# Will this change to a Trainium2 kernel pass its check?

The kernel runs 3 model parts in a row (pe, gru, lumina) on the 8 cores of one Trainium2 chip. It is written with Tile and Bass and kept as a source tree under src/, which a build step joins into one file. The check builds it, runs it in the instruction-level simulator with the race detector on, and compares the outputs with a reference. The source before the change passes.

## The change

~~~diff
--- a/src/pe/front.py
+++ b/src/pe/front.py
@@ -3,9 +3,9 @@
 from src.lumina import load as l_load
 from src.pe import attention, ln_a, load, proj, qkv
 from src.pe import config as c
-PE = """H12 T0 H2 c0 c1 T1 c2 c3 c4 c5 B K0 T2 Q0 T3 V0 T4 T5 K1 k0 T6 Q1 q0 T7 V1 k1 T8 q1 T9 K2 k2
+PE = """H12 T0 H3 T1 H2 B K0 T2 Q0 T3 V0 c0 c1 T4 c2 c3 c4 c5 T5 K1 k0 T6 Q1 q0 T7 V1 k1 T8 q1 T9 K2 k2
         P0 Q2 P1 V2 P2 V3 q2 P3 V4 P4 h1 P5 h1"""
-ACT = "D0 D1 T0 T1 W c0 c1 T2 c2 c3 B K0 T3 c4 c5 Q0 V0 T4 T5 K1 T6 Q1 T7 V1 T8 T9 K2 Q2 V2 V3 V4"
+ACT = "T0 W T1 B K0 T2 Q0 D0 T3 V0 c0 c1 D1 T4 c2 c3 c4 c5 T5 K1 T6 Q1 T7 V1 T8 T9 K2 Q2 V2 V3 V4"
 DVE = """S0 G0 S1 N0 G1 S2 N1 A W G2 S3 N2 G3 S4 N3 G4 S5 N4 G5 S6 N5 G6 S7 N6 G7 S8 N7 G8 S9 N8 G9 k0 q0 N9 k1 q1 k2
          M0 M1 M2 M3 q2 M4 M5"""
 UNIT = {"K": lambda g: 2 * g, "Q": lambda g: 2 * g + 1}
--- a/src/pe/load.py
+++ b/src/pe/load.py
@@ -4,14 +4,17 @@
 VECS = (("pe_g_m", 0, 8), ("pe_b_m", 8, 8), ("pe_b_up", 16, 32))
 BC = ("pe_ls_a", "pe_b_o", "pe_ls_m", "pe_b_down")
 def first(nc, t, ins, stream):
-    k = {}
-    act, sp = nc.scalar, nc.sync
+    k = {"w": [], "cs": []}
+    sp, pool = nc.sync, nc.gpsimd
     x = ins["pe_x"].rearrange("(n p) d -> p n d", p=128)
+    weights = {0: (1, "pe_w_k"), 1: (0, "pe_w_q"), 2: (2, "pe_w_v")}
     for i in range(c.TILES):
         k["x", i] = stream.load(sp, t["x"][:, i, :], x[:, i, :])
-    k["w"] = [stream.load(act, t["wraw"][:, m, :, :], ins[name].rearrange("(p j) n -> p j n", j=8)) for m, name in ((1, "pe_w_k"), (0, "pe_w_q"), (2, "pe_w_v"))]
-    k["cs"] = [x for j, name in enumerate(("pe_cos", "pe_sin")) for x in rope.load(stream, act, ins[name], t["csrow"], j, ((0, 4), (512, 4), (1024, 2)))]
-    pool = nc.gpsimd
+        if i in weights:
+            m, name = weights[i]
+            k["w"].append(stream.load(sp, t["wraw"][:, m, :, :], ins[name].rearrange("(p j) n -> p j n", j=8)))
+        if i in (3, 4):
+            k["cs"] += rope.load(stream, sp, ins[("pe_cos", "pe_sin")[i - 3]], t["csrow"], i - 3, ((0, 4), (512, 4), (1024, 2)))
     k["gb"] = [stream.load(pool, t["gb_a"][:, j, :], ins[name].rearrange("(p j) -> p j", j=8)) for j, name in enumerate(("pe_g_a", "pe_b_a"))]
     k["bqk"] = [stream.load(pool, t["bqk"][:, j : j + 1], ins[name].rearrange("(p o) -> p o", o=1)) for j, name in enumerate(("pe_b_q", "pe_b_k"))]
     k["bv"] = stream.load(pool, t["bvraw"][:, :], ins["pe_b_v"][:].partition_broadcast(1))
--- a/src/pe/qkv.py
+++ b/src/pe/qkv.py
@@ -22,18 +22,19 @@
 def table_block(nc, a, t, k, s, x):
     j, at, w, tile = block(x)
     s.cd.wait(nc.tensor, 2 * j + 2)
+    s.cs.wait(nc.tensor, x - 3)
+    s.vv.wait(nc.tensor, 1 if x == 2 else 0)
     for n in range(w):
-        last = rope.transpose(nc, t["csdup"], j, tile + n, w, n, k.ident, a.bank(2 + x, 128 * w))
+        last = rope.transpose(nc, t["csdup"], j, tile + n, w, n, k.ident, a.bank(4 + x % 4, 128 * w))
     s.ct.up(last)
 def store_block(nc, a, t, s, x):
     j, at, w, _ = block(x)
     s.ct.wait(nc.scalar, x + 1)
-    s.cs.up(nc.scalar.copy(t[("cosT", "sinT")[j]][:, at : at + 128 * w], a.bank(2 + x, 128 * w)))
+    s.cs.up(nc.scalar.copy(t[("cosT", "sinT")[j]][:, at : at + 128 * w], a.bank(4 + x % 4, 128 * w)))
 def project(nc, a, t, s, m):
     col, at, n, _ = unit(m)
     s.ws.wait(nc.tensor, 8)
     s.ht.wait(nc.tensor, (at + n) // 128)
-    s.cs.wait(nc.tensor, m % 2 + 1)
     s.qb.wait(nc.tensor, m - 1)
     ps = a.bank(2 + m % 2, n)
     for ch in range(c.K):
@@ -66,7 +67,7 @@
     s.ws.wait(nc.tensor, 8)
     s.ht.wait(nc.tensor, 2 * v + 2)
     s.be.wait(nc.tensor, 3)
-    s.cs.wait(nc.tensor, v % 2 + 5)
+    s.cs.wait(nc.tensor, 4 if v else 0)
     s.vv.wait(nc.tensor, v - 1)
     for i in range(2):
         ps = a.bank(6 + v % 2, 128, at=128 * i)
~~~

## Review

The diff reorders the PE, ACT lists in src/pe/front.py, moves weight and cos/sin loads from the scalar queue to sync, and moves table banks to 4 + x % 4. The question is what each list token dispatches to, and which semaphores the front phase declares.

~~~text
$ cat -n src/pe/front.py | sed -n '1,80p'
1	from src.common.sems import sems
2	from src.common.warm import warm
3	from src.lumina import load as l_load
4	from src.pe import attention, ln_a, load, proj, qkv
5	from src.pe import config as c
6	PE = """H12 T0 H2 c0 c1 T1 c2 c3 c4 c5 B K0 T2 Q0 T3 V0 T4 T5 K1 k0 T6 Q1 q0 T7 V1 k1 T8 q1 T9 K2 k2
7	        P0 Q2 P1 V2 P2 V3 q2 P3 V4 P4 h1 P5 h1"""
8	ACT = "D0 D1 T0 T1 W c0 c1 T2 c2 c3 B K0 T3 c4 c5 Q0 V0 T4 T5 K1 T6 Q1 T7 V1 T8 T9 K2 Q2 V2 V3 V4"
9	DVE = """S0 G0 S1 N0 G1 S2 N1 A W G2 S3 N2 G3 S4 N3 G4 S5 N4 G5 S6 N5 G6 S7 N6 G7 S8 N7 G8 S9 N8 G9 k0 q0 N9 k1 q1 k2
10	         M0 M1 M2 M3 q2 M4 M5"""
11	UNIT = {"K": lambda g: 2 * g, "Q": lambda g: 2 * g + 1}
12	def steps(order):
13	    for step in order.split():
14	        yield step[0], int(step[1:] or 0)
15	def section(tc, a, t, k, ins, stream):
16	    nc = tc.nc
17	    s = sems(tc, "pf", "vt vec bm be ws st ag ve rs hr tr ht cd ct cs pj qb rt t1 qc ro fr pv vv s mx nm nt st2 ex po ln rc nd pp wo fin")
18	    done = {}
19	    a.used.clear()
20	    with tc.tile_critical(name="pe_front", done=done):
21	        tk = load.first(nc, t, ins, stream)
22	        nc.scalar.preload_act_table_set("natural_log_exp_and_others")
23	        tk |= load.second(nc, t, ins, stream, tk)
24	        for i in range(c.TILES):
25	            ln_a.rstd(nc, t, k, s, i)
26	        qkv.frame(nc, t, s)
27	        for op, i in steps(PE):
28	            if op == "T":
29	                ln_a.transpose(nc, a, t, k, s, i)
30	            elif op == "B":
31	                ln_a.biases(nc, a, t, s, stream, tk)
32	            elif op in "Hh":
33	                s.vv.wait(nc.tensor, 5 if op == "h" else 0)
34	                warm(nc, a, t, i, 6 if op == "h" else 1)
35	            elif op == "c":
36	                qkv.table_block(nc, a, t, k, s, i)
37	            elif op == "P":
38	                attention.score_pair(nc, a, t, s, i)
39	            elif op == "V":
40	                qkv.values(nc, a, t, s, i)
41	            elif op in "KQ":
42	                qkv.project(nc, a, t, s, UNIT[op](i))
43	            else:
44	                qkv.rotate(nc, a, t, k, s, UNIT[op.upper()](i))
45	        for op, i in steps(ACT):
46	            if op == "D":
47	                qkv.duplicate(nc, t, s, stream, tk, i)
48	            elif op == "W":
49	                ln_a.scale_weights(nc, t, s, stream, tk, nc.scalar, range(3))
50	            elif op == "T":
51	                ln_a.evacuate(nc, a, t, s, i)
52	            elif op == "B":
53	                ln_a.store_biases(nc, a, t, s, stream, tk)
54	            elif op == "c":
55	                qkv.store_block(nc, a, t, s, i)
56	            elif op == "V":
57	                qkv.store_values(nc, a, t, s, i)
58	            else:
59	                qkv.add_bias(nc, a, t, s, UNIT[op](i))
60	        for op, i in steps(DVE):
61	            if op == "S":
62	                ln_a.stats(nc, t, s, stream, tk, i)
63	            elif op == "G":
64	                ln_a.aggregate(nc, t, s, i)
65	            elif op == "N":
66	                ln_a.normalize(nc, t, s, i)
67	            elif op == "M":
68	                attention.max_pair(nc, a, t, s, i)
69	            elif op == "A":
70	                ln_a.gain(nc, t, s, stream, tk)
71	            elif op == "W":
72	                ln_a.scale_weights(nc, t, s, stream, tk, nc.vector, range(3, 8))
73	            else:
74	                qkv.combine(nc, a, t, s, UNIT[op.upper()](i))
75	        attention.programs(nc, a, t, k, s)
76	        s.vv.wait(nc.sync, 5)
77	        s.ro.wait(nc.sync, 12)
78	        tk["w_down"] = load.down(nc, t, ins, stream, 1)
79	        tk |= l_load.modulation(nc, t, ins, stream)
80	        proj.fold_scale(nc, t, s, stream, tk)
~~~

Lines 27 to 59 map the tokens of the PE and ACT lists: c is table_block and store_block, H and h call warm with 1 or 6, D is duplicate. From the changed H2 and H3 tokens and the hunk in src/pe/qkv.py, the question is which banks and counts table_block, project, values, rotate and the stores use, and what orders them.

~~~text
$ cat -n src/pe/qkv.py | sed -n '1,80p'
1	from concourse import mybir
2	from src.common import rope
3	from src.pe import config as c
4	AF = mybir.ActivationFunctionType
5	ALU = mybir.AluOpType
6	def unit(m):
7	    at, n = c.GROUPS[m // 2]
8	    return (0 if m % 2 else 1), at, n, ("QA", "QB") if m % 2 else ("KA", "KB")
9	def frame(nc, t, s):
10	    s.rs.wait(nc.gpsimd, c.TILES)
11	    jobs = [(name, slice(half, half + 64), 0.0) for name, half in (("QA", 64), ("QB", 0), ("KA", 64), ("KB", 0))]
12	    for name, rows, value in jobs + [("KA", slice(64, 65), 1.0), ("KB", slice(0, 1), 1.0)]:
13	        s.fr.wait(nc.gpsimd, s.fr.n)
14	        s.fr.up(nc.gpsimd.memset(t[name][rows, :], value))
15	def duplicate(nc, t, s, stream, tk, j):
16	    for ticket in tk["cs"][3 * j : 3 * j + 3]:
17	        stream.need(nc.scalar, ticket)
18	    for h in range(2):
19	        s.cd.up(rope.duplicate(nc, t["csrow"], t["csdup"], c.TILES, j, h))
20	def block(x):
21	    return x // 3, *((0, 4, 0), (512, 4, 4), (1024, 2, 8))[x % 3]
22	def table_block(nc, a, t, k, s, x):
23	    j, at, w, tile = block(x)
24	    s.cd.wait(nc.tensor, 2 * j + 2)
25	    for n in range(w):
26	        last = rope.transpose(nc, t["csdup"], j, tile + n, w, n, k.ident, a.bank(2 + x, 128 * w))
27	    s.ct.up(last)
28	def store_block(nc, a, t, s, x):
29	    j, at, w, _ = block(x)
30	    s.ct.wait(nc.scalar, x + 1)
31	    s.cs.up(nc.scalar.copy(t[("cosT", "sinT")[j]][:, at : at + 128 * w], a.bank(2 + x, 128 * w)))
32	def project(nc, a, t, s, m):
33	    col, at, n, _ = unit(m)
34	    s.ws.wait(nc.tensor, 8)
35	    s.ht.wait(nc.tensor, (at + n) // 128)
36	    s.cs.wait(nc.tensor, m % 2 + 1)
37	    s.qb.wait(nc.tensor, m - 1)
38	    ps = a.bank(2 + m % 2, n)
39	    for ch in range(c.K):
40	        last = nc.tensor.matmul(ps, lhsT=t["wqkv"][:, col, ch, :], rhs=t["hT"][:, ch, at : at + n], start=ch == 0, stop=ch == c.K - 1)
41	    s.pj.up(last)
42	def add_bias(nc, a, t, s, m):
43	    col, at, n, _ = unit(m)
44	    s.be.wait(nc.scalar, 2)
45	    s.pj.wait(nc.scalar, m + 1)
46	    s.qb.up(nc.scalar.activation(t["qk0"][:, col, at : at + n], a.bank(2 + m % 2, n), AF.Identity, bias=t["beff"][:, col : col + 1]))
47	def rotate(nc, a, t, k, s, m):
48	    col, at, n, _ = unit(m)
49	    s.qb.wait(nc.tensor, m + 1)
50	    s.cs.wait(nc.tensor, 6)
51	    s.t1.wait(nc.tensor, m - 1)
52	    s.rt.up(nc.tensor.matmul(a.bank(4 + m % 2, n), lhsT=k.rot, rhs=t["qk0"][:, col, at : at + n], start=True, stop=True))
53	def combine(nc, a, t, s, m):
54	    col, at, n, names = unit(m)
55	    cols = slice(at, at + n)
56	    q, tmp = t["qk0"][:, col, cols], t["rope_tmp"][:, m % 2, 0:n]
57	    s.cs.wait(nc.vector, 6)
58	    s.rt.wait(nc.vector, m + 1)
59	    s.t1.up(nc.vector.tensor_tensor(out=tmp, in0=a.bank(4 + m % 2, n), in1=t["sinT"][:, cols], op=ALU.mult))
60	    s.qc.up(nc.vector.tensor_tensor(out=q, in0=q, in1=t["cosT"][:, cols], op=ALU.mult))
61	    s.qc.wait(nc.vector, m + 1)
62	    for h, name in enumerate(names):
63	        rows = slice(64 * h, 64 * h + 64)
64	        s.ro.up(nc.vector.tensor_tensor(out=t[name][rows, cols], in0=q[rows], in1=tmp[rows], op=ALU.add))
65	def values(nc, a, t, s, v):
66	    s.ws.wait(nc.tensor, 8)
67	    s.ht.wait(nc.tensor, 2 * v + 2)
68	    s.be.wait(nc.tensor, 3)
69	    s.cs.wait(nc.tensor, v % 2 + 5)
70	    s.vv.wait(nc.tensor, v - 1)
71	    for i in range(2):
72	        ps = a.bank(6 + v % 2, 128, at=128 * i)
73	        for ch in range(c.K):
74	            nc.tensor.matmul(ps, lhsT=t["hT"][:, ch, 128 * (2 * v + i) : 128 * (2 * v + i) + 128], rhs=t["wqkv"][:, 2, ch, :], start=ch == 0, stop=False)
75	        last = nc.tensor.matmul(ps, lhsT=t["ones"][0:1, :], rhs=t["bvrow"][:, :], start=False, stop=True)
76	    s.pv.up(last)
77	def store_values(nc, a, t, s, v):
78	    s.pv.wait(nc.scalar, v + 1)
79	    out = t["V"][:, 2 * v : 2 * v + 2, :].rearrange("p n (x d) -> p n x d", x=3)[:, :, 0::2, :]
80	    s.vv.up(nc.scalar.copy(out, a.bank(6 + v % 2, 256).rearrange("p (n x d) -> p n x d", n=2, x=2)))
~~~

Blocks c0 to c5 move to banks 4, 5, 6, 7, 4, 5. Lines 50 and 57 leave rotate and combine with cs 6; at line 69 the diff gives values cs 4, but V0 no cs wait; project loses its cs wait for banks 2 and 3. The hazards are a leftover owner of banks 4 to 7 or 2 and 3, order cycles between PE and ACT, and moved loads. From the B and T tokens, which banks do biases and transpose use?

~~~text
$ cat -n src/pe/ln_a.py | sed -n '1,80p'
1	from concourse import mybir
2	from src.common import norm
3	from src.pe import config as c
4	AF = mybir.ActivationFunctionType
5	ALU = mybir.AluOpType
6	def gain(nc, t, s, stream, tk):
7	    stream.need(nc.vector, tk["gb"][0])
8	    s.vec.up(nc.vector.tensor_copy(t["gain"][:, :], t["gb_a"][:, 0, :]))
9	def biases(nc, a, t, s, stream, tk):
10	    pe = nc.tensor
11	    for ticket in [tk["gb"][1]] + tk["w"] + [tk["bv"]]:
12	        stream.need(pe, ticket)
13	    s.ht.wait(pe, 2)
14	    b_a = t["gb_a"][:, 1, :]
15	    for m in range(2):
16	        for ch in range(c.K):
17	            pe.matmul(a.bank(1, 1, at=m), lhsT=t["wraw"][:, m, ch, :], rhs=b_a[:, ch : ch + 1], start=ch == 0, stop=ch == c.K - 1)
18	    row = a.bank(1, 128, rows=slice(0, 1), at=64)
19	    for ch in range(c.K):
20	        pe.matmul(row, lhsT=b_a[:, ch : ch + 1], rhs=t["wraw"][:, 2, ch, :], start=ch == 0, stop=False)
21	    s.bm.up(pe.matmul(row, lhsT=t["ones"][0:1, 0:1], rhs=t["bvraw"][:, :], start=False, stop=True))
22	def store_biases(nc, a, t, s, stream, tk):
23	    for ticket in tk["bqk"]:
24	        stream.need(nc.scalar, ticket)
25	    s.bm.wait(nc.scalar, 1)
26	    for m in range(2):
27	        s.be.up(nc.scalar.activation(t["beff"][:, m : m + 1], a.bank(1, 1, at=m), AF.Identity, bias=t["bqk"][:, m : m + 1]))
28	    s.be.up(nc.scalar.copy(t["bvrow"][:, :], a.bank(1, 128, rows=slice(0, 1), at=64)))
29	def scale_weights(nc, t, s, stream, tk, eng, chunks):
30	    s.vec.wait(eng, 1)
31	    for ticket in tk["w"]:
32	        stream.need(eng, ticket)
33	    for ch in chunks:
34	        out, w, g = t["wqkv"][:, :, ch, :], t["wraw"][:, :, ch, :], t["gain"][:, ch : ch + 1]
35	        if eng is nc.scalar:
36	            s.ws.up(eng.activation(out, w, AF.Copy, scale=g))
37	        else:
38	            s.ws.up(eng.tensor_scalar(out, w, g, None, ALU.mult))
39	def stats(nc, t, s, stream, tk, i):
40	    stream.need(nc.vector, tk["x", i])
41	    raw = t["raw"][:, i % 2, :]
42	    for j in range(2):
43	        s.st.up(nc.vector.bn_stats(out=raw[:, 6 * j : 6 * j + 6], in_=t["x"][:, i, 512 * j : 512 * j + 512]))
44	def aggregate(nc, t, s, i):
45	    s.st.wait(nc.vector, 2 * i + 2)
46	    s.ag.up(nc.vector.bn_aggr(out=t["mv"][:, i, :], in_=t["raw"][:, i % 2, :]))
47	def rstd(nc, t, k, s, i):
48	    s.ag.wait(nc.gpsimd, i + 1)
49	    s.rs.up(norm.rstd(nc, t["mv"][:, i, 1:2], t["rs"][:, i : i + 1], k.mhalf[:, 0:1], c.EPS, s.ve))
50	def normalize(nc, t, s, i):
51	    s.rs.wait(nc.vector, i + 1)
52	    s.tr.wait(nc.vector, i - 2)
53	    s.hr.up(norm.normalize(nc, t[f"hrow{i % 3}"][:, :], t["x"][:, i, :], t["mv"][:, i, 0:1], t["rs"][:, i : i + 1]))
54	def transpose(nc, a, t, k, s, i):
55	    s.hr.wait(nc.tensor, i + 1)
56	    s.ht.wait(nc.tensor, i - 1)
57	    s.be.wait(nc.tensor, 3 if i == 3 else 0)
58	    ps, h = a.bank_bf(i % 2), t[f"hrow{i % 3}"]
59	    for ch in range(c.K):
60	        last = nc.tensor.transpose(ps[:, 128 * ch : 128 * ch + 128], h[:, ch :: c.K], k.ident)
61	    s.tr.up(last)
62	def evacuate(nc, a, t, s, i):
63	    s.tr.wait(nc.scalar, i + 1)
64	    ps = a.bank_bf(i % 2).rearrange("p (c r) -> p c r", c=c.K)
65	    s.ht.up(nc.scalar.copy(t["hT"][:, :, 128 * i : 128 * i + 128], ps))
~~~

Lines 17, 18 and 58 show biases in bank 1 and transpose i in bank i % 2; T1 fills bank 1, and evacuate reads it on nc.scalar. The new list puts H2 after T1, and line 34 of src/pe/front.py passes 1. From the warm import there, the question is what warm writes, where, and whether it waits for the read of T1.

~~~text
$ cat -n src/common/warm.py | sed -n '1,30p'
1	def warm(nc, a, t, n, bank=7, times=4):
2	    ones = t["ones"][:, :].unsqueeze(1).broadcast_to([128, times, 128])
3	    for _ in range(n):
4	        last = nc.tensor.matmul(a.bank(bank, 128 * times).rearrange("p (n c) -> p n c", n=times), lhsT=t["ones"][:, :], rhs=ones, start=True, stop=True)
5	    return last
~~~

The placement of banks decides the hazard of H2 after T1. From the calls a.bank and a.bank_bf in src/pe/ln_a.py and src/pe/qkv.py, the question is where these are defined, so that bank 1 and the half-precision bank 1 can be compared as memory.

~~~text
$ grep -rnE 'def bank|def bank_bf|used' src
src/pe/front.py:19:    a.used.clear()
src/pe/back.py:8:    a.used.clear()
src/common/arena.py:9:    def __init__(self, used):
src/common/arena.py:11:        self.used = used
src/common/arena.py:13:        self.used.add(name)
src/common/arena.py:22:        self.used = set()
src/common/arena.py:23:        self.t = Tensors(self.used)
src/common/arena.py:34:    def bank(self, i, cols=BANK, rows=slice(0, 128), at=0):
src/common/arena.py:37:        self.used.add(i // 2)
src/common/arena.py:39:    def bank_bf(self, i, cols=2 * BANK, rows=slice(0, 128), at=0):
src/common/arena.py:48:        names = [n for n in self.used if n not in but]
~~~

Lines 1 to 5 of src/common/warm.py show nc.tensor matmuls into the passed bank, with no wait and no increment; bank is at line 34 and bank_bf at line 39 of src/common/arena.py. From those lines, the question is whether bank 1 and bank_bf 1 are the same PSUM bytes, and whether the arena adds any ordering.

~~~text
$ cat -n src/common/arena.py | sed -n '1,60p'
1	from concourse import mybir
2	BF = mybir.dt.bfloat16
3	F32 = mybir.dt.float32
4	SIZE = {BF: 2, F32: 4}
5	REGIONS = {"A": (0, 65536), "B": (65536, 65536), "C": (131072, 16384), "D": (147456, 65344)}
6	TOTAL = 212800
7	BANK = 512
8	class Tensors(dict):
9	    def __init__(self, used):
10	        super().__init__()
11	        self.used = used
12	    def __getitem__(self, name):
13	        self.used.add(name)
14	        return super().__getitem__(name)
15	class Arena:
16	    def __init__(self, nc):
17	        self.nc = nc
18	        base = -(-nc.sbuf_base // 32) * 32
19	        self.slab = nc.alloc_sbuf_tensor("arena_slab", [128, TOTAL], mybir.dt.uint8)
20	        self.base = base
21	        self.pairs = [nc.alloc_psum_tensor(f"banks{2 * i}{2 * i + 1}", [128, 2 * BANK], F32) for i in range(4)]
22	        self.used = set()
23	        self.t = Tensors(self.used)
24	    def place(self, plan):
25	        for name, (region, offset, shape, dtype) in plan.items():
26	            start, room = REGIONS[region]
27	            size = SIZE[dtype]
28	            for n in shape[1:]:
29	                size *= n
30	            assert offset % 32 == 0 and offset + size <= room, (name, offset, size, room)
31	            assert name not in self.t, name
32	            self.t[name] = self.nc.alloc_sbuf_tensor_at(name, list(shape), dtype, offset=self.base + start + offset)
33	        return self.t
34	    def bank(self, i, cols=BANK, rows=slice(0, 128), at=0):
35	        start = BANK * (i % 2) + at
36	        assert start + cols <= 2 * BANK
37	        self.used.add(i // 2)
38	        return self.pairs[i // 2][rows, start : start + cols]
39	    def bank_bf(self, i, cols=2 * BANK, rows=slice(0, 128), at=0):
40	        return self.bank(i, cols // 2, rows, at // 2).bitcast(BF)
41	    def whole(self, *names):
42	        out = []
43	        for n in names:
44	            x = self.pairs[n] if isinstance(n, int) else dict.__getitem__(self.t, n)
45	            out.append(x[tuple(slice(None) for _ in x.shape)])
46	        return out
47	    def touched(self, *but):
48	        names = [n for n in self.used if n not in but]
49	        return self.whole(*sorted(names, key=str))
~~~

Lines 34 to 40 make bank_bf 1 a bitcast of bank 1, columns 512 to 1023 of pair 0, and add no wait; H2 writes all 512 columns of it. From the sems import in src/pe/front.py, the question is whether wait with 0 on line 33 there gives an instruction or any ordering.

~~~text
$ cat -n src/common/sems.py | sed -n '1,50p'
1	class Sem:
2	    def __init__(self, tc, name):
3	        self.sem = tc.alloc_semaphore(name)
4	        self.n = 0
5	        self.seen = {}
6	    def up(self, inst, by=1):
7	        inst.then_inc(self.sem, by)
8	        self.n += by
9	        return self.n
10	    def wait(self, engine, value):
11	        key = str(engine.engine)
12	        if value > self.seen.get(key, 0):
13	            engine.wait_ge(self.sem, value)
14	            self.seen[key] = value
15	def sems(tc, prefix, names):
16	    space = type("Sems", (), {})()
17	    for name in names.split():
18	        setattr(space, name, Sem(tc, f"{prefix}_{name}"))
19	    return space
~~~

Lines 10 to 14 emit no wait for 0, so line 33 of src/pe/front.py orders nothing before H2. The moved loads remain an open hazard: the diff gives sync three weights and two tables. From stream.load and stream.need, the question is where the stream counts DMA completions per queue and what a need waits for.

~~~text
$ grep -rnE 'class Stream|def load|def need|stream = |wait_ge|then_inc|dma_start\(' src/common
src/common/stream.py:2:class Stream:
src/common/stream.py:7:    def load(self, queue, out, in_):
src/common/stream.py:14:            queue.wait_ge(sem, 16 * turn)
src/common/stream.py:15:        queue.dma_start(out=out, in_=in_).then_inc(sem, 16)
src/common/stream.py:18:    def need(self, engine, ticket):
src/common/stream.py:22:            engine.wait_ge(sem, value)
src/common/rope.py:3:def load(stream, queue, source, csrow, j, blocks):
src/common/sems.py:7:        inst.then_inc(self.sem, by)
src/common/sems.py:13:            engine.wait_ge(self.sem, value)
~~~

The result pointed to src/common/stream.py: line 14 has a wait on the queue before line 15 starts the DMA, and need waits at line 22. The question is whether that wait at line 14 can block sync, and whether increments of two queues can meet one need.

~~~text
$ cat -n src/common/stream.py | sed -n '1,30p'
1	DEPTH = 12
2	class Stream:
3	    def __init__(self, tc):
4	        self.tc = tc
5	        self.rings = {}
6	        self.seen = {}
7	    def load(self, queue, out, in_):
8	        key = str(queue.engine)
9	        if key not in self.rings:
10	            self.rings[key] = [0, [self.tc.alloc_semaphore(f"load_{key.split('.')[-1]}_{i}") for i in range(DEPTH)]]
11	        ring = self.rings[key]
12	        turn, sem = ring[0] // DEPTH, ring[1][ring[0] % DEPTH]
13	        if turn:
14	            queue.wait_ge(sem, 16 * turn)
15	        queue.dma_start(out=out, in_=in_).then_inc(sem, 16)
16	        ring[0] += 1
17	        return sem, 16 * (turn + 1)
18	    def need(self, engine, ticket):
19	        sem, value = ticket
20	        key = (str(engine.engine), sem.num)
21	        if value > self.seen.get(key, 0):
22	            engine.wait_ge(sem, value)
23	            self.seen[key] = value
~~~

Lines 10 to 17 give each queue its own rings, and line 14 waits for an earlier load of the same queue, so moved loads of sync wait on DMAs alone and tickets stay distinct. From the D and c tokens and the import in src/pe/qkv.py, the question is which engine rope.duplicate uses, and whether it orders csdup before rope.transpose.

~~~text
$ cat -n src/common/rope.py | sed -n '1,40p'
1	from concourse import mybir
2	ALU = mybir.AluOpType
3	def load(stream, queue, source, csrow, j, blocks):
4	    tickets, tile = [], 0
5	    for at, w in blocks:
6	        src = source[at : at + 128 * w, :].rearrange("(p n) d -> p n d", n=w)
7	        tickets.append(stream.load(queue, csrow[:, j, tile : tile + w, :], src))
8	        tile += w
9	    return tickets
10	def duplicate(nc, csrow, out, n, j, h):
11	    dst = out[:, j, :, 64 * h : 64 * h + 64].rearrange("p n (i two) -> p n i two", two=2)
12	    return nc.scalar.copy(dst, csrow[:, j, :, :].unsqueeze(3).broadcast_to([128, n, 32, 2]))
13	def transpose(nc, dup, j, tile, w, n, ident, ps):
14	    return nc.tensor.matmul(ps[:, n :: w] if w > 1 else ps, lhsT=dup[:, j, tile, :], rhs=ident, start=True, stop=True, skip_group_check=True)
~~~

Lines 10 to 14 show csdup copied on nc.scalar and read by nc.tensor, which cd on line 24 of src/pe/qkv.py orders. The heaviest hazard is H2 writing bank 1 while evacuate reads T1. The question is how the simulator sources describe a race on PSUM, since that sets the verdict's name.

~~~text
$ grep -rnE '(race.*(psum|PSUM))|((psum|PSUM).*race)|[Rr]ace.?(detect|condition)' lib/concourse
(library or docs, not printed)
~~~

The first 40 of 183 lines, mostly lib/concourse/bass.py, timeline_sim.py and sliced_timeline_sim.py, show detection on by default and do not show how PSUM races are described; that stays open. From unit in src/pe/qkv.py, the question is the size of each group, because the ht counts of K0, K1 and K2 decide whether PE and ACT can block.

~~~text
$ grep -rnE '^(GROUPS|TILES|K) *=|GROUPS|^[A-Z, ]*TILES.*=' src/pe/config.py
2:TILES = ROWS // 128
3:K = D // 128
9:GROUPS = ((0, 256), (256, 512), (768, 512))
~~~

GROUPS gives ht counts 256/128 = 2, 768/128 = 6 and 1280/128 = 10 for K0, K1 and K2; T1, T5 and T9 stand before them on both lists, so no block shows there. The bank 1 hazard fires: H2 follows T1 on PE without a wait for ht 2. The open point is which name the check gives. What does the check report for the changed kernel?

## Verdict

1. The change moves weight and table loads to sync, tables to banks 4 to 7, and the two-matmul warm-up H2 from before T1 to after it.
2. Loads: src/common/stream.py:10-17 counts per queue, and line 14 waits for earlier DMAs of that queue; no block found.
3. Tables: c2 waits for vv 1 (V0 left bank 6); c4 and c5 wait for cs 1 and 2; values waits for cs 4, except V0, which has no cs wait; rotate waits for cs 6 (src/pe/qkv.py:50). Project needs no cs in banks 2 and 3, since tables left them.
4. Order: c0, c3 and c2 on PE need D0, D1 and V0 of ACT, which stand on ACT before the copies of those blocks; GROUPS give ht 2, 6 and 10, met by T1, T5 and T9. No cycle found.
5. Bank 1: T1 writes it (src/pe/ln_a.py:58-61), and evacuate reads it on nc.scalar after tr 2 (63-65). The old H2 came before T1. Now H2 writes all 512 columns (src/common/warm.py:4; src/pe/front.py:34 passes bank 1) right after T1. Line 33 waits for vv 0, which emits nothing (src/common/sems.py:12). The ht 2 wait stands in biases, after H2 (ln_a.py:13). src/common/arena.py:34-40 makes both views the same bytes. Nothing orders the write against the read.
6. This weighs most: a data race, with corrupted hT likely. How the detector words a PSUM race was not read.

Forecast: data race.

## The check

~~~text
tile_stack_pe_gru_lumina.py: 40 modules, 1534 lines
E   concourse.bass_interp.WorkerRaceCondition: Worker process crashed during simulation: 1 (exit code 1), 2 (exit code 1), 3 (exit code 1), 4 (exit code 1), 5 (exit code 1), 6 (exit code 1), 7 (exit code 1), 8 (exit code 1)
E   Worker 1 raised bass_rust.PsumBankConflict: PSUM bank conflict (core 0): Activation READ(banks01) and the earlier PE WRITE(banks01) both use PSUM bank 1, partitions 0-31, and nothing orders them: the earlier instruction is PE instruction #33 and engine Activation is only synchronized with PE instructions through #31. Two engines may not access one 2048-byte PSUM bank within the same 32-partition quadrant at the same time, reads included and whether or not their bytes overlap (here partitions 0-127 on PE and 0-127 on Activation): the bank is one single-ported RAM per partition and the hardware does not arbitrate. On trn2 the NEFF runs to completion and NRT reports TRAINIUM_NC_ERROR_TYPE_PSUM_COLLISION (NRT_EXEC_COMPLETED_WITH_ERR, code 1004), a colliding read can return corrupted data and a colliding Activation or DVE write is mostly dropped; measured for every pairing of a PE write, an Activation read or write and a DVE read or write in one block, clean across quadrants and across banks. Order the two with a semaphore wait, or put them on different banks. (neuron-cc's scheduler f
E   Prior Instruction I-349 :  PE Matmult out=[dt.float32@banks01_set+512:[[1024, 128], [1, 512]]] in=[dt.bfloat16@timed_kernel/ones_155_set:[[128, 128], [0, 4], [1, 128]], dt.bfloat16@timed_kernel/ones_155_set:[[128, 128], [1, 128]]] start_tensor_calc=True stop_tensor_calc=True tile_size=(128, 128) tile_position=(0, 0)  layer=timed_kernel
E   Current Instruction I-674 : ACT TensorCopy wait:S[pf_tr]>=2 out=[dt.bfloat16@timed_kernel/hT_109_set+128:[[10240, 128], [1280, 8], [1, 128]]] in=[dt.bfloat16@banks01_set+1024:[[2048, 128], [1, 1024]]]  update:S[pf_ht]++1 layer=timed_kernel
E   Prior WRITE AP: PhysicalAccessPattern(ap=[[1024, 128], [1, 512]], offset=512, dtype=dt.float32, dynamic_ap_info=None, memref='banks01', memsetref='banks01_set', shape_register=None, bass_ap=None)
E   Current READ AP: PhysicalAccessPattern(ap=[[2048, 128], [1, 1024]], offset=1024, dtype=dt.bfloat16, dynamic_ap_info=None, memref='banks01', memsetref='banks01_set', shape_register=None, bass_ap=None)
E   Prior Instruction Traceback:
E     File "test_sim_stack_pe_gru_lumina.py", line 1161, in test_tile_stack_pe_gru_lumina
E       _rtest()
E     File "test_sim_stack_pe_gru_lumina.py", line 867, in test_tile_stack_pe_gru_lumina
E       _ret = tile_stack_pe_gru_lumina_kernel(tc, ins, outs)
E     File "src/main.py:8, in tile_stack_pe_gru_lumina_kernel
E       schedule__run(tc, ins, outs)
E     File "src/schedule.py:32, in schedule__run
E       tk = pe_front__section(tc, a, t, k, ins, stream)
E     File "src/pe/front.py:34, in pe_front__section
E       common_warm__warm(nc, a, t, i, 6 if op == "h" else 1)
E     File "src/common/warm.py:4, in common_warm__warm
E       last = nc.tensor.matmul(a.bank(bank, 128 * times).rearrange("p (n c) -> p n c", n=times), lhsT=t["ones"][:, :], rhs=ones, start=True, stop=True)
E   Current Instruction Traceback:
E     File "test_sim_stack_pe_gru_lumina.py", line 1161, in test_tile_stack_pe_gru_lumina
E       _rtest()
E     File "test_sim_stack_pe_gru_lumina.py", line 867, in test_tile_stack_pe_gru_lumina
E       _ret = tile_stack_pe_gru_lumina_kernel(tc, ins, outs)
E     File "src/main.py:8, in tile_stack_pe_gru_lumina_kernel
E       schedule__run(tc, ins, outs)
E     File "src/schedule.py:32, in schedule__run
E       tk = pe_front__section(tc, a, t, k, ins, stream)
E     File "src/pe/front.py:51, in pe_front__section
E       pe_ln_a__evacuate(nc, a, t, s, i)
E     File "src/pe/ln_a.py:65, in pe_ln_a__evacuate
E       s.ht.up(nc.scalar.copy(t["hT"][:, :, 128 * i : 128 * i + 128], ps))
E   (The other workers' errors are in this exception's `raised`, and on stderr.)
1 failed
~~~

## Finding the cause

The output names a PSUM bank conflict: evacuate of T1 reads bank 1 while PE matmul 33 from src/pe/front.py:34 writes it. A bank with no pending reader near H2 would cure it. The traceback leads to src/schedule.py:32; the question is what runs before pe_front__section, and whether it leaves other banks in use.

~~~text
$ cat -n src/schedule.py | sed -n '1,60p'
1	from src.common import exchange
2	from src.common.arena import BF, Arena
3	from src.common.consts import Consts
4	from src.common.stream import Stream
5	from src.gru import drive, recur
6	from src.gru import load as gru_load
7	from src.gru import out as gru_out
8	from src.gru.plan import PLAN as GRU_PLAN
9	from src.lumina import attention as l_attention
10	from src.lumina import fold, ln, mod
11	from src.lumina import load as l_load
12	from src.lumina import mlp as l_mlp
13	from src.lumina import out as l_out
14	from src.lumina import proj as l_proj
15	from src.lumina import qkv as l_qkv
16	from src.lumina.plan import EARLY as LUMINA_EARLY
17	from src.lumina.plan import PLAN as LUMINA_PLAN
18	from src.pe import back, front, load
19	from src.pe import out as pe_out
20	from src.pe.plan import PLAN as PE_PLAN
21	def run(tc, ins, outs):
22	    nc = tc.nc
23	    pid = nc.sync.partition_id()
24	    a = Arena(nc)
25	    k = Consts(tc, a)
26	    t = a.place(PE_PLAN)
27	    a.place(LUMINA_EARLY)
28	    nc.vector.memset(t["ones"][:, :], 1.0)
29	    nc.vector.memset(t["V"][:, :, 64:128], 1.0)
30	    k.early(nc)
31	    stream = Stream(tc)
32	    tk = front.section(tc, a, t, k, ins, stream)
33	    tc.no_sync_barrier()
34	    load.own_rows(nc, t, ins, pid)
35	    k.late(nc)
36	    exchange.scatter(tc, [(t["recv_g"][:, :, :], t["send_g"][:, :, :]), (t["recv_e"][:, :, :], t["send_e"][:, :, :])])
37	    back.section(tc, a, t, k, ins, stream, tk)
38	    flat = mod.gather(tc, t)
39	    pe_out.send(tc, t, outs[0])
40	    gru_layer(tc, a, k, t, ins, outs)
41	    lumina_layer(tc, a, k, t, ins, outs, flat)
42	def gru_layer(tc, a, k, t, ins, outs):
43	    nc = tc.nc
44	    a.place(GRU_PLAN)
45	    nc.gpsimd.memset(t["ghb"][:, :], 0.0)
46	    gru_load.weights(nc, t, ins)
47	    gru_load.small(nc, t, ins)
48	    gru_load.last_rows(nc, t, t["y_g"])
49	    drive.inputs(nc, a, t, k, t["y_g"])
50	    drive.state(nc, a, t, k)
51	    for s in range(6):
52	        recur.step(nc, a, t, k, s)
53	    gru_out.early(nc, a, t, t["y_g"])
54	    gru_out.last(nc, a, t)
55	    gru_out.send(tc, t, outs[1])
56	def lumina_layer(tc, a, k, t, ins, outs, flat):
57	    nc = tc.nc
58	    a.place(LUMINA_PLAN)
59	    nc.vector.memset(t["lV"][:, :, :, :], 1.0)
60	    nc.vector.memset(t["lnmx"][:, :, :, :], 0.0)
~~~

Lines 28 to 32 show two vector memsets and k.early before front.section. Bank 6 is the value that h already passes on src/pe/front.py:34. From that value, the question is where src/pe and src/common use PSUM banks, so that readers of bank 6 before V0, if there are some, are found.

~~~text
$ grep -rnE 'bank(_bf)?\(|warm\(|pairs|alloc_psum' src
src/pe/proj.py:27:                last = nc.tensor.matmul(a.bank(n, rows=slice(0, 96)), lhsT=t["recv_g"][:, ch, :], rhs=t["w_o"][:, ch, 512 * n : 512 * n + 512], start=ch == 0, stop=ch == 7)
src/pe/proj.py:32:                last = nc.tensor.matmul(a.bank(2, rows=slice(64 * n, 64 * n + 64)), lhsT=t["recv_e"][:, ch, :], rhs=t["w_o"][:, ch, 512 * n : 512 * n + 512], start=ch == 0, stop=ch == 7)
src/pe/proj.py:39:    s.xa.up(nc.vector.tensor_tensor(out=xb, in0=a.bank(n if own == "g" else 2, rows=rows), in1=xb, op=ALU.add))
src/pe/mlp.py:19:    ps = a.bank(UP_BANKS[m % 4], 160)
src/pe/mlp.py:25:    s.ge.up(nc.scalar.activation(t["hid"][:, m, :], a.bank(UP_BANKS[m % 4], 160), AF.Gelu_apprx_tanh, bias=t["vec"][:, 16 + m : 17 + m]))
src/pe/mlp.py:32:        last = nc.tensor.matmul(a.bank(2 + n, rows=slice(0, 96)), lhsT=t["hid"][:, m, 0:96], rhs=t["w_down"][:, m, 512 * n : 512 * n + 512], start=i == 0, stop=i == M - 1)
src/pe/mlp.py:37:        last = nc.tensor.matmul(a.bank(6, rows=slice(64 * n, 64 * n + 64)), lhsT=t["hid"][:, m, 96:160], rhs=t["w_down"][:, m, 512 * n : 512 * n + 512], start=i == 0, stop=i == M - 1)
src/pe/mlp.py:45:    s.fy.up(nc.vector.tensor_tensor(out=tmp, in0=a.bank(2 + n if own == "g" else 6, rows=rows), in1=bc(t, own, 2)[:, cols], op=ALU.mult))
src/pe/front.py:34:                warm(nc, a, t, i, 6 if op == "h" else 1)
src/pe/ln_m.py:11:    s.vt.up(nc.tensor.transpose(a.bank_bf(3, 48, at=64), t["vrow"][:, :], k.ident[0:48, 0:48]))
src/pe/ln_m.py:14:    s.vec.up(nc.scalar.copy(t["vec"][:, :], a.bank_bf(3, 48, at=64)))
src/pe/ln_m.py:32:    s.fm.up(norm.fold_mix(nc, a.bank(3, 2), k.mix2, mv(t, "e")))
src/pe/ln_m.py:35:    s.fo.up(nc.vector.tensor_copy(mv(t, "e"), a.bank(3, 2)))
src/pe/ln_m.py:52:            ps = a.bank_bf(4 + ch // 5, 96, at=128 * (ch % 5))
src/pe/ln_m.py:60:            last = nc.tensor.transpose(a.bank_bf(3 - j // 2, 128, at=128 * (j % 2)), h[:, 128 * j : 128 * j + 128], k.ident)
src/pe/ln_m.py:75:            scale(nc, t, s, eng, ch, t["h2T"][:, ch, 0:96], a.bank_bf(4 + ch // 5, 96, at=128 * (ch % 5)))
src/pe/ln_m.py:80:                scale(nc, t, s, eng, 4 * f + j, t["h2T"][:, 4 * f + j, 96:160], a.bank_bf(3 - j // 2, 64, at=128 * (j % 2) + 64 * f))
src/pe/ln_a.py:17:            pe.matmul(a.bank(1, 1, at=m), lhsT=t["wraw"][:, m, ch, :], rhs=b_a[:, ch : ch + 1], start=ch == 0, stop=ch == c.K - 1)
src/pe/ln_a.py:18:    row = a.bank(1, 128, rows=slice(0, 1), at=64)
src/pe/ln_a.py:27:        s.be.up(nc.scalar.activation(t["beff"][:, m : m + 1], a.bank(1, 1, at=m), AF.Identity, bias=t["bqk"][:, m : m + 1]))
src/pe/ln_a.py:28:    s.be.up(nc.scalar.copy(t["bvrow"][:, :], a.bank(1, 128, rows=slice(0, 1), at=64)))
src/pe/ln_a.py:58:    ps, h = a.bank_bf(i % 2), t[f"hrow{i % 3}"]
src/pe/ln_a.py:64:    ps = a.bank_bf(i % 2).rearrange("p (c r) -> p c r", c=c.K)
src/pe/attention.py:25:        last = nc.tensor.matmul(a.bank((u + h) % 3, w), lhsT=t["Q" + x][head(h), q], rhs=t["K" + x][head(h), at : at + w], start=True, stop=True)
src/pe/attention.py:31:        s.mx.up(attend.maxima(nc, a.bank((use(p) + h) % 3, CHUNKS[p % 3][1]), t["mx"][:, i % 2, h, p % 3 : p % 3 + 1]))
src/pe/attention.py:42:            last = nc.tensor.transpose(a.bank_bf(u % 3, 128, rows=row, at=128 * i), t["nmx"][:, tile(b, i), h : h + 1], k.ident)
src/pe/attention.py:50:        last = nc.vector.tensor_copy(t["Q" + x][row, BLOCKS[b] : BLOCKS[b] + Q], a.bank_bf(u % 3, 256, rows=row))
src/pe/attention.py:65:            last = nc.tensor.matmul(a.bank(pair + h, Q, at=Q * kt), lhsT=t["K" + x][:, 128 * j : 128 * j + 128], rhs=t["Q" + x][:, q], start=True, stop=True)
src/pe/attention.py:70:    s.ex.up(nc.scalar.activation(t["PT"][:, n % 3, :], a.bank(4 + 2 * (n % 2), 1024), AF.Exp, scale=c.SCALE))
src/pe/attention.py:79:            last = nc.tensor.matmul(a.bank(3, Q, at=Q * h), lhsT=t["V"][:, j, 64 * h : 64 * h + 128], rhs=t["PT"][:, n % 3, 512 * h + Q * kt : 512 * h + Q * kt + Q],
src/pe/attention.py:87:        s.ln.up(attend.log_sums(nc, a.bank(3, Q, rows=head(1 - h), at=Q * h), rc[head(h)]))
src/pe/attention.py:94:        ps, rc = a.bank(3, Q, rows=head(h), at=Q * h), t["rc"][head(h), b % 2, :]
src/pe/attention.py:105:    pairs = iter(range(6, 6 * n_blocks))
src/pe/attention.py:113:            score_pair(nc, a, t, s, next(pairs))
src/pe/attention.py:116:            score_pair(nc, a, t, s, next(pairs))
src/pe/qkv.py:28:        last = rope.transpose(nc, t["csdup"], j, tile + n, w, n, k.ident, a.bank(4 + x % 4, 128 * w))
src/pe/qkv.py:33:    s.cs.up(nc.scalar.copy(t[("cosT", "sinT")[j]][:, at : at + 128 * w], a.bank(4 + x % 4, 128 * w)))
src/pe/qkv.py:39:    ps = a.bank(2 + m % 2, n)
src/pe/qkv.py:47:    s.qb.up(nc.scalar.activation(t["qk0"][:, col, at : at + n], a.bank(2 + m % 2, n), AF.Identity, bias=t["beff"][:, col : col + 1]))
src/pe/qkv.py:53:    s.rt.up(nc.tensor.matmul(a.bank(4 + m % 2, n), lhsT=k.rot, rhs=t["qk0"][:, col, at : at + n], start=True, stop=True))
(96 lines in all)
~~~

The 40 lines of 96 cover src/pe in part and show no reader of bank 6 in the front before store_values; no line of src/common was printed. k.early on line 30 of src/schedule.py is still open. The question is whether src/common uses PSUM before the front.

~~~text
$ grep -rnE 'bank(_bf)?\(|warm\(|nc\.tensor|def early|def late|psum' src/common
src/common/norm.py:6:    return nc.tensor.matmul(ps, lhsT=mix, rhs=mv, start=True, stop=True)
src/common/warm.py:1:def warm(nc, a, t, n, bank=7, times=4):
src/common/warm.py:4:        last = nc.tensor.matmul(a.bank(bank, 128 * times).rearrange("p (n c) -> p n c", n=times), lhsT=t["ones"][:, :], rhs=ones, start=True, stop=True)
src/common/arena.py:21:        self.pairs = [nc.alloc_psum_tensor(f"banks{2 * i}{2 * i + 1}", [128, 2 * BANK], F32) for i in range(4)]
src/common/arena.py:34:    def bank(self, i, cols=BANK, rows=slice(0, 128), at=0):
src/common/arena.py:39:    def bank_bf(self, i, cols=2 * BANK, rows=slice(0, 128), at=0):
src/common/arena.py:40:        return self.bank(i, cols // 2, rows, at // 2).bitcast(BF)
src/common/consts.py:31:    def early(self, nc):
src/common/consts.py:35:    def late(self, nc):
src/common/rope.py:14:    return nc.tensor.matmul(ps[:, n :: w] if w > 1 else ps, lhsT=dup[:, j, tile, :], rhs=ident, start=True, stop=True, skip_group_check=True)
~~~

The src/common lines show no nc.tensor instruction within the lines of Consts printed, and the PSUM tensors begin in the arena. In the front, bank 6 is first read by store_values of V0 after pv 1. Does sending the H warm-up to bank 6 as well remove the reported conflict and leave the rest of the check clean?

The message names PSUM bank 1: PE matmul #33, from src/pe/front.py:34 through src/common/warm.py:4, writes columns 512 to 1023 of banks01, and the ACT copy of src/pe/ln_a.py:65 reads the same bank. The copy waits for pf_tr >= 2, so T1's transposes are ordered before it, but H2's matmuls follow them on PE. The vv wait of 0 on front.py:33 emits nothing, and warm has no wait; the ht 2 wait stands in biases (ln_a.py:13), after H2. The change set this off in the PE list on front.py:6, which moved H2 from before T1 to between T1 and B. Warming in bank 6 avoids the bank; PE itself orders these writes before V0 writes there, and store_values reads it after pv 1.

~~~diff
--- a/src/pe/front.py
+++ b/src/pe/front.py
@@ -31,7 +31,7 @@
                 ln_a.biases(nc, a, t, s, stream, tk)
             elif op in "Hh":
                 s.vv.wait(nc.tensor, 5 if op == "h" else 0)
-                warm(nc, a, t, i, 6 if op == "h" else 1)
+                warm(nc, a, t, i, 6)
             elif op == "c":
                 qkv.table_block(nc, a, t, k, s, i)
             elif op == "P":
~~~

The conflict on bank 1 between the warm-up and evacuate should be gone, since PE then touches bank 1 after T1 in biases, which waits for ht 2. Table, project and values waits were traced without another hazard, so the check will likely pass, with outputs matching the reference.

~~~text
tile_stack_pe_gru_lumina.py: 40 modules, 1534 lines
Relative error of output 0 in the simulator: 3.135e-03
Relative error of output 1 in the simulator: 4.352e-03
Relative error of output 2 in the simulator: 4.836e-03
1 passed
~~~

## Why

The changed PE list in src/pe/front.py puts H2 between T1 and B. T1's transposes fill PSUM bank 1, and evacuate (src/pe/ln_a.py:65) copies that bank to hT on ACT after pf_tr >= 2. H2's matmuls in src/common/warm.py carry no wait, and the wait for vv 0 emits nothing; the ht 2 wait comes later, in biases. The check raised WorkerRaceCondition with PsumBankConflict: ACT's read was ordered with PE through #31, while warm-up matmul #33 wrote the bank. Sending every H warm-up to bank 6 passed; that run moved H12 and H3 too, so it does not isolate H2.

Here the waitless H2 failed in bank 1 between T1 and B, whereas H2 in bank 1 before T1, as in the original source, and H2 in bank 6 after T1 both held.

Read before the verdict: src/pe/front.py:1-80, src/pe/qkv.py:1-80, src/pe/ln_a.py:1-80, src/common/warm.py:1-30, src/common/arena.py:1-60, src/common/sems.py:1-50, src/common/stream.py:1-30, src/common/rope.py:1-40.
